# Will this change to a Trainium2 kernel pass its check?

The kernel runs 4 model parts in a row (aimv2, gmlpb, mamba370, rnnt) on the 8 cores of one Trainium2 chip. It is written with Tile and Bass and kept as a source tree under src/, which a build step joins into one file. The check builds it, runs it in the instruction-level simulator with the race detector on, and compares the outputs with a reference. The source before the change passes.

## The change

~~~diff
--- a/src/aimv2/dense.py
+++ b/src/aimv2/dense.py
@@ -9,7 +9,7 @@
 from src.gmlpb.loads import constants
 from src.mamba370 import weights
 EARLY = 4
-ISSUE = {1: "down01", 2: "win1", 4: "win2", 5: "down10"}
+ISSUE = {1: "win2", 2: "wout1"}
 def dense(k):
     nc = k.nc
     with section(k, "aimv2_dense"):
@@ -20,14 +20,14 @@
                 offset.row_sum(k, sums, 4 * h + c)
             k.stream.release(f"wp{h}", *sums.at[f"WS{4 * h + 3}"])
         diagonal = offset.diagonal(k, sums)
-        k.stream.issue("wzv")
+        k.stream.issue("down00")
         rows = constants(k, k.io[0])
         own.last_sums()
         own.sums(0)
         own.last_root()
         c = own.sums(1)
         k.pe.hold(nc.sync, c)
-        k.stream.issue("wpg")
+        k.stream.issue("down02")
         ready = [own.last_turn(k.bank[6])]
         own.root()
         for lane, c in ready:
@@ -35,15 +35,12 @@
         gate_up.ahead(k, 0, (k.bank[0], k.bank[1]))
         ready += own.turn((k.bank[7], k.bank[6]))
         gate_up.ahead(k, 1, (k.bank[2], k.bank[3]))
-        k.stream.take(nc.vector)
         nc.scalar.preload_act_table_set(SILU)
         def behind(g):
             if g in ISSUE:
                 k.stream.issue(ISSUE[g])
             if g == 1:
-                weights.halves(k)
-            if 2 <= g <= 4:
-                weights.fold(k, g - 2)
+                weights.half_taps(k)
         ready = gate_up.gate_up(k, ready, behind)
         nc.scalar.preload_act_table_set(LN_EXP)
         k.act(nc.scalar.activation(k["hf"][:], k["spread"][:, vectors.A_LOG], ACT.Exp))
@@ -79,7 +76,7 @@
         pairs = (k.bank[6], k.bank[4]), seconds[0:2]
         sums = gate_up.later(k, 0, pairs[0])
         k.pe.hold(nc.sync, sums[1])
-        k.stream.issue("wout1")
+        k.stream.issue("down10")
         gelued = list(dense_in.gelu_first(k, counts, banks))
         k.act.hold(nc.tensor, done[1])
         gate_up.later(k, 1, pairs[1], 0, EARLY)
--- a/src/common/vectors.py
+++ b/src/common/vectors.py
@@ -17,7 +17,7 @@
     "prow": (RECV + 8704, [128, 768], BF16),
     "hf": (CONST + 4352, [128, 4], F32),
     "h0": (CONST + 1664, [SEQ, 512], BF16),
-    "ghalf": (CONST + 4640, [128, 4], F32),
+    "arrived": (CONST + 4640, [1, 4], F32),
 }
 def column(k, name, n):
     return k["cols"][:, FIRST[name]:FIRST[name] + n]
--- a/src/gmlpb/dense_out.py
+++ b/src/gmlpb/dense_out.py
@@ -1,9 +1,10 @@
 from src.aimv2 import gate_up
-from src.aimv2.down import first_part, rest_out, rest_sums
+from src.aimv2.down import first_part
 from src.common.dims import ABC, ALU, LN_EXP
-from src.common.pe import Feed, warm
+from src.common.pe import warm
 from src.common.section import behind, finished, section
-from src.gmlpb.spatial import FIRST, LOADED
+from src.gmlpb.spatial import FIRST
+from src.mamba370 import weights
 from src.mamba370.own import norm_in, turned
 from src.rnnt import drive, loop
 def dense_out(k):
@@ -12,6 +13,7 @@
         nc.scalar.preload_act_table_set(LN_EXP)
         prod, y, out = k["prod"], k["y1"], k.bank[4]
         u, row = k["uT"], slice(96, 97)
+        gains = weights.gains(k)
         k.stream.ready(nc.tensor, "wout0", "wout1")
         nc.tensor.matmul(out[0:ABC, :], k["ones"][row, 0:ABC], k["brow"][row, 0:512], start=True, stop=False)
         for g in range(3):
@@ -22,6 +24,10 @@
                 for i in range(2):
                     half = slice(64 * i, 64 * i + 64)
                     dve.hold(nc.tensor, dve(nc.vector.tensor_tensor(prod[half, tiles], k["recv3_1"][half].rearrange("p (j i) t -> p i j t", i=2)[:, i], u[half, tiles], ALU.mult)))
+            if g == 0:
+                dve.hold(nc.sync)
+                k.stream.issue("wzv")
+                k.stream.take(nc.vector)
             for t in range(4 * g, 4 * g + 4):
                 mm = nc.tensor.matmul(out[0:ABC, :], prod[:, t, :], k[f"wout{t // 6}"][:, t % 6, :], start=False, stop=t == 11)
         c = pe(mm)
@@ -38,18 +44,30 @@
         finished(k, "y1T", (k.act, copied))
         multiplied = gate_up.later_mul(k, 1, (k.bank[5], k.bank[7]))
         finished(k, "hid", (dve, multiplied))
+        k.pool.hold(nc.tensor, gains)
+        vector, scalar = (nc.vector, dve), (nc.scalar, k.act)
+        folded = weights.fold(k, "pg", (k.bank[2], k.bank[4]), (scalar, vector))
+        dve.hold(nc.tensor, sent)
+        folded.append(weights.fold_dt(k, k.bank[0], *scalar))
+        k.stream.release("wpg", pe, pe.n)
+        dve.hold(nc.tensor, multiplied)
+        folded += weights.fold(k, "val", (k.bank[5], k.bank[7]), (scalar, vector))
         dve.hold(nc.vector, multiplied)
         first_part(k, k.bank[FIRST], summed)
+        for lane, c in folded[0:2]:
+            lane.hold(nc.tensor, c)
+        folded += weights.fold(k, "z", (k.bank[2], k.bank[4]), (scalar, scalar))
+        k.stream.release("wzv", pe, pe.n)
+        finished(k, "gdiag", (pe, pe.n))
+        finished(k, "wf", *folded)
         loop.first(k, k.bank[3])
         drive.bias_columns(k)
-        dve.hold(nc.tensor, multiplied)
-        rest = Feed(rest_sums(k, k.bank[2], 0, LOADED))
-        rest.drain()
         summed = pe.n
-        last = warm(k, k.bank[4], 1)
+        last = warm(k, k.bank[6], 1)
         k.pool(nc.gpsimd.memset(k["pre"][:, :, 0:4], 0.0))
-        rest_out(k, k.bank[2], summed, "x1_1")
-        finished(k, [f"bank{b}" for b in (0, 1, 2, 3, 5, FIRST, 7)], (pe, summed), (dve, dve.n), (k.act, copied))
-        finished(k, "bank4", (pe, last))
+        for b, at in zip((2, 4, 0, 5, 7, 2, 4), folded, strict=True):
+            finished(k, f"bank{b}", (pe, summed), at)
+        finished(k, ["bank1", "bank3"], (pe, summed), (dve, dve.n), (k.act, copied))
+        finished(k, "bank6", (pe, last), (dve, dve.n))
         behind(k)
 
--- a/src/mamba370/loads.py
+++ b/src/mamba370/loads.py
@@ -10,6 +10,6 @@
     return lambda k: [(ALL, k.ins["mamba370_w_o"][1024 * h:1024 * h + 1024, 0:512].rearrange("(k p) n -> p k n", p=128))]
 def _own(k):
     return [(ALL, k.ins["mamba370_w_o"][bass.ds(k.core * 256, 256), 512:1024].rearrange("(f p) n -> p f n", p=128))]
-W_IN = [("wzv", [128, 2, 8, 256], _zv), ("wpg", [128, 8, 260], _pg), ("wf", [128, 4, 772], None)]
+W_IN = [("wpg", [128, 8, 260], _pg), ("wzv", [128, 2, 8, 256], _zv), ("wf", [128, 4, 772], None)]
 W_OUT = [*[(f"mwo{h}", [128, 8, 512], _out(h)) for h in range(2)], ("mwos", [128, 2, 512], _own)]
 
--- a/src/mamba370/plan.py
+++ b/src/mamba370/plan.py
@@ -3,6 +3,7 @@
 from src.common.dims import AB, BF16, CORES, F32
 from src.mamba370.config import DIM, T
 PLAN = {
+    "gdiag": (W + 59136, [128, 8, 128], BF16),
     "dtap": (W + 41856, [128, 16, 128], BF16),
     "dskip": (W + 45952, [128, 2, 128], BF16),
     "hn": (W + 16896, [AB, 512], BF16),
--- a/src/mamba370/sequence.py
+++ b/src/mamba370/sequence.py
@@ -109,7 +109,7 @@
             part.out(t, *(act if t % 2 else dve))
         k.pe.hold(nc.sync, opened)
         k.stream.issue("rin1")
-        left.take(6)
+        left.take(7)
         finished(k, ["bank3", "bank4", "bank6"], (k.pe, opened))
         finished(k, "bank0", (k.pe, k.pe.n))
         for t, b in enumerate((5, 1, 2, 7)):
--- a/src/mamba370/weights.py
+++ b/src/mamba370/weights.py
@@ -1,22 +1,37 @@
 from src.common.dims import ALU
 from src.common.vectors import SKIP, column
-def halves(k):
+PARTS = {"z": 0, "val": 256, "pg": 512}
+def half_taps(k):
     taps = column(k, "taps", 16)
     k.dve.hold(k.nc.vector)
     k.dve(k.nc.vector.tensor_scalar(taps, taps, 0.5, None, ALU.mult))
-    k.dve(k.nc.vector.tensor_scalar(k["ghalf"][:], column(k, "mamba370_g_a", 8)[:, 4:8], 0.5, None, ALU.mult))
-def fold(k, part):
-    nc, dve, wf, cols = k.nc, k.dve, k["wf"], column(k, "mamba370_g_a", 8)
-    name, src, n = ("wpg", k["wpg"], 260) if part == 2 else ("wzv", k["wzv"][:, part], 256)
-    k.stream.ready(nc.vector, name)
-    lo, g, half = 256 * part, k["ghalf"][:] if part == 0 else cols[:, 4:8], (0.5, ALU.mult) if part == 0 else (None,)
+def gains(k):
+    shape, g = [128, 8, 128], column(k, "mamba370_g_a", 8)
+    return k.pool(k.nc.gpsimd.tensor_tensor(k["gdiag"][:], k["ident"][:].unsqueeze(1).to_broadcast(shape), g.unsqueeze(2).to_broadcast(shape), ALU.mult))
+def _source(k, part):
+    return ("wpg", k["wpg"]) if part == "pg" else ("wzv", k["wzv"][:, part == "val"])
+def _copy(k, out, src, engine, lane, scale):
+    if engine is k.nc.scalar:
+        return lane, lane(engine.mul(out, src, scale))
+    return lane, lane(engine.tensor_scalar(out, src, scale, None, ALU.mult))
+def fold(k, part, banks, engines):
+    nc, out, lo = k.nc, [], PARTS[part]
+    name, src = _source(k, part)
+    k.stream.ready(nc.tensor, name)
+    for n, (bank, at) in enumerate(zip(banks, engines, strict=True)):
+        for i in range(2):
+            for half in (2 * n + i, 2 * n + i + 4):
+                last = nc.tensor.matmul(bank[:, 256 * i:256 * i + 256], k["gdiag"][:, half, :], src[:, half, 0:256], start=half < 4, stop=half >= 4)
+        k.pe.hold(at[0], k.pe(last))
+        out.append(_copy(k, k["wf"][:, 2 * n:2 * n + 2, lo:lo + 256], bank[:].rearrange("p (i f) -> p i f", i=2), *at, 0.5 if part == "z" else 1.0))
+    return out
+def fold_dt(k, bank, engine, lane):
+    nc = k.nc
     for kt in range(4):
-        last = nc.vector.tensor_scalar(wf[:, kt, lo:lo + n], src[:, kt, 0:n], cols[:, kt:kt + 1], half[0], ALU.mult, *half[1:])
-    dve(last)
-    dve.hold(nc.vector)
-    for kt in range(4):
-        last = nc.vector.scalar_tensor_tensor(wf[:, kt, lo:lo + n], src[:, kt + 4, 0:n], g[:, kt:kt + 1], wf[:, kt, lo:lo + n], ALU.mult, ALU.add)
-    k.stream.release(name, dve, dve(last), last=part > 0)
+        for half in (kt, kt + 4):
+            last = nc.tensor.matmul(bank[:, 4 * kt:4 * kt + 4], k["gdiag"][:, half, :], k["wpg"][:, half, 256:260], start=half < 4, stop=half >= 4)
+    k.pe.hold(engine, k.pe(last))
+    return _copy(k, k["wf"][:, :, 768:772], bank[:, 0:16].rearrange("p (t h) -> p t h", t=4), engine, lane, 1.0)
 def tap_diagonals(k):
     nc = k.nc
     for j in range(16):
--- a/src/rnnt/last.py
+++ b/src/rnnt/last.py
@@ -2,16 +2,15 @@
 from src.common.dims import LN_EXP, SIGMOID
 from src.common.pe import Feed
 from src.common.section import behind, finished, section
-from src.gmlpb.spatial import LOADED
 from src.mamba370 import own
 from src.rnnt import drive, loop, mlp
 LOADS = {0: "rup0", 2: "rup1", 3: "rdn0", 5: "rdn1"}
-FIRST = (2, 1, 0, 0, 0, 0, 0, 0, 0, 0)
-REST = (0, 0, 1, 1, 1, 0, 1, 1, 1, 1)
+FIRST = (1, 1, 0, 0, 0, 0, 0, 0, 0, 0)
+REST = (1, 1, 1, 1, 1, 1, 1, 1, 1, 2)
 def last(k):
     nc = k.nc
     with section(k, "last"):
-        rest = Feed(rest_sums(k, k.bank[5], LOADED, 22))
+        rest = Feed(rest_sums(k, k.bank[5], 0, 22))
         padded = k.pool(nc.gpsimd.memset(k["trC"][:], 0.0))
         gained = own.gained(k)
         product = Feed(own.w_out(k, gained, k.bank[2]))
--- a/src/schedule.py
+++ b/src/schedule.py
@@ -10,17 +10,17 @@
 from src.mamba370.sequence import sequence
 from src.rnnt.last import last
 from src.rnnt import loads as rnnt_loads
-LOADS = [*gmlpb_loads.POSITION, *aimv2_loads.FIRST, *mamba_loads.W_IN, *aimv2_loads.DOWN[0],
-         *gmlpb_loads.W_IN, gmlpb_loads.W_OUT[0], aimv2_loads.DOWN[1][0], gmlpb_loads.W_OUT[1], aimv2_loads.DOWN[1][1], mamba_loads.W_OUT[2], aimv2_loads.DOWN[1][2],
+LOADS = [*gmlpb_loads.POSITION, *aimv2_loads.FIRST, *aimv2_loads.DOWN[0], *gmlpb_loads.W_IN, *gmlpb_loads.W_OUT, aimv2_loads.DOWN[1][0],
+         *mamba_loads.W_IN, aimv2_loads.DOWN[1][1], mamba_loads.W_OUT[2], aimv2_loads.DOWN[1][2],
          *mamba_loads.W_OUT[:2], *rnnt_loads.GATES[2:], *rnnt_loads.GATES[:2], *rnnt_loads.DENSE]
 SLOT = [*range(14), 1,
         0, 2, 3,
-        4, 5, 6,
-        7, 0, 2, 14,
-        8, 10, 9,
-        0, 11, 13, 12,
-        2, 7, 1, 14,
-        10, 3, 13, 12, 0]
+        4, 5, 6, 14, 7,
+        8, 9, 4, 5,
+        6, 10, 11,
+        12, 13,
+        1, 7, 14, 9,
+        10, 5, 13, 12, 4]
 def run(k):
     attention(k)
     turn = "R e S t -> S e R t"
@@ -31,11 +31,11 @@
     exchange.send(k, *[(k[f"recv3_{q}"][:], k[f"send3_{q}"][:], "R f S t -> S f R t") for q in range(2)])
     dense_out(k)
     exchange.send(k, (k["recv4"][:], k["send4"][:], "R p q l -> S p R q l"))
-    arrived = k.nc.gpsimd.tensor_copy(k["ghalf"][0:1, 0:1], k["recv4"][0:1, 0, 0, 0:1])
+    arrived = k.nc.gpsimd.tensor_copy(k["arrived"][0:1, 0:1], k["recv4"][0:1, 0, 0, 0:1])
     early = outputs.gather_early(k, arrived)
     sequence(k)
     exchange.send(k, *[(k[f"recv5_{f}"][:], k[f"send5_{f}"][:], "R p S l -> S p R l") for f in range(2)])
-    arrived = k.nc.gpsimd.tensor_copy(k["ghalf"][0:1, 1:2], k["recv5_1"][0:1, 0, 0:1])
+    arrived = k.nc.gpsimd.tensor_copy(k["arrived"][0:1, 1:2], k["recv5_1"][0:1, 0, 0:1])
     with k.tc.issue_after(arrived.ins):
         exchange.send(k, *[(k[f"recvb_{i}"][:], k[f"sendb_{i}"][:], "R p S q l -> S p R q l") for i in range(2)])
     outputs.store_early(k, *early)
~~~

## Review

The change moves the fold of the Mamba input weights from the vector engine to matmuls in dense_out. What does src/gmlpb/dense_out.py hold before the change?

~~~text
$ cat -n src/gmlpb/dense_out.py | sed -n '1,60p'
1	from src.aimv2 import gate_up
2	from src.aimv2.down import first_part, rest_out, rest_sums
3	from src.common.dims import ABC, ALU, LN_EXP
4	from src.common.pe import Feed, warm
5	from src.common.section import behind, finished, section
6	from src.gmlpb.spatial import FIRST, LOADED
7	from src.mamba370.own import norm_in, turned
8	from src.rnnt import drive, loop
9	def dense_out(k):
10	    nc, pe, dve = k.nc, k.pe, k.dve
11	    with section(k, "gmlpb_out"):
12	        nc.scalar.preload_act_table_set(LN_EXP)
13	        prod, y, out = k["prod"], k["y1"], k.bank[4]
14	        u, row = k["uT"], slice(96, 97)
15	        k.stream.ready(nc.tensor, "wout0", "wout1")
16	        nc.tensor.matmul(out[0:ABC, :], k["ones"][row, 0:ABC], k["brow"][row, 0:512], start=True, stop=False)
17	        for g in range(3):
18	            tiles = slice(4 * g, 4 * g + 4)
19	            if g < 2:
20	                dve.hold(nc.tensor, dve(nc.vector.tensor_tensor(prod[:, tiles], k["recv3_0"][:, tiles], u[:, tiles], ALU.mult)))
21	            else:
22	                for i in range(2):
23	                    half = slice(64 * i, 64 * i + 64)
24	                    dve.hold(nc.tensor, dve(nc.vector.tensor_tensor(prod[half, tiles], k["recv3_1"][half].rearrange("p (j i) t -> p i j t", i=2)[:, i], u[half, tiles], ALU.mult)))
25	            for t in range(4 * g, 4 * g + 4):
26	                mm = nc.tensor.matmul(out[0:ABC, :], prod[:, t, :], k[f"wout{t // 6}"][:, t % 6, :], start=False, stop=t == 11)
27	        c = pe(mm)
28	        for h in range(2):
29	            k.stream.release(f"wout{h}", pe, c)
30	        pe.hold(nc.vector, c)
31	        added = dve(nc.vector.tensor_tensor(y[:], out[0:ABC, :], k["y0_0"][:, 0:512], ALU.add))
32	        finished(k, "y1", (dve, added))
33	        k.first.drain()
34	        summed = pe.n
35	        sent = norm_in(k, added, k.bank[0])
36	        finished(k, "send4", (dve, sent))
37	        copied = turned(k, added, k.bank[1])
38	        finished(k, "y1T", (k.act, copied))
39	        multiplied = gate_up.later_mul(k, 1, (k.bank[5], k.bank[7]))
40	        finished(k, "hid", (dve, multiplied))
41	        dve.hold(nc.vector, multiplied)
42	        first_part(k, k.bank[FIRST], summed)
43	        loop.first(k, k.bank[3])
44	        drive.bias_columns(k)
45	        dve.hold(nc.tensor, multiplied)
46	        rest = Feed(rest_sums(k, k.bank[2], 0, LOADED))
47	        rest.drain()
48	        summed = pe.n
49	        last = warm(k, k.bank[4], 1)
50	        k.pool(nc.gpsimd.memset(k["pre"][:, :, 0:4], 0.0))
51	        rest_out(k, k.bank[2], summed, "x1_1")
52	        finished(k, [f"bank{b}" for b in (0, 1, 2, 3, 5, FIRST, 7)], (pe, summed), (dve, dve.n), (k.act, copied))
53	        finished(k, "bank4", (pe, last))
54	        behind(k)
~~~

The changed sequence section takes seven instead of six from its left feed. What does src/mamba370/sequence.py issue and read?

~~~text
$ cat -n src/mamba370/sequence.py | sed -n '1,80p'
1	from src.aimv2.down import first_pieces
2	from src.common.dims import LN_EXP
3	from src.common.lanes import Steps
4	from src.common.pe import Feed
5	from src.common.section import behind, finished, section
6	from src.gmlpb.spatial import LOADED
7	from src.mamba370 import link, steps
8	from src.mamba370.mix import Mix
9	from src.mamba370.partial import Partial
10	from src.mamba370.project import Project, in_order
11	from src.rnnt import drive, loop
12	from src.rnnt.loads import biases
13	EXP = "exp_and_others"
14	def sequence(k):
15	    nc, bank = k.nc, k.bank
16	    act, dve = (nc.scalar, k.act), (nc.vector, k.dve)
17	    with section(k, "mamba_sequence"):
18	        s = Steps(k)
19	        p, mix, part = Project(k, s), Mix(k, s, bank[5:7]), Partial(k, s)
20	        in_order(k, s)
21	        s.need(nc.sync, "in4")
22	        k.stream.issue("rin0")
23	        rows = biases(k, k.io[0])
24	        p.dense("3", bank[1])
25	        steps.sizes(k, s, bank[7])
26	        part.gain()
27	        p.evac("3", *dve)
28	        p.dense("2", bank[2])
29	        steps.logs(k, s, bank[7])
30	        nc.scalar.preload_act_table_set(EXP)
31	        p.dense("0", bank[0])
32	        p.evac("2", *dve)
33	        steps.softplus(k, s)
34	        steps.run(k, s, bank[7])
35	        p.dense("1", bank[1], "E3")
36	        p.evac("0", *act)
37	        steps.parts(k, s, bank[7])
38	        steps.rows(k, s, bank[7])
39	        p.evac("1", *act)
40	        p.conv("2", bank[3])
41	        steps.rows_out(k, s, bank[7])
42	        p.conv("3", bank[4])
43	        p.tanh("2")
44	        mix.spread(0)
45	        p.silu("2")
46	        mix.spread(1)
47	        p.tanh("3")
48	        mix.cut(0)
49	        p.conv("1", bank[3], "U2")
50	        p.silu("3")
51	        mix.near(0)
52	        mix.cut(1)
53	        p.conv("0", bank[4], "U3")
54	        p.tanh("1")
55	        mix.near(1)
56	        link.links(k, s, [bank[2], bank[0], bank[7]])
57	        p.silu("1")
58	        p.tanh("0")
59	        p.dense("z1", bank[1], "E1")
60	        link.diagonal(k, s)
61	        mix.far(0)
62	        p.silu("0")
63	        link.behind(k, s)
64	        mix.acc = bank[3:5]
65	        mix.spread(2)
66	        mix.skip(0, "U1")
67	        link.turn_values(k, s, bank[7], "behind")
68	        mix.far(1)
69	        mix.cut(2)
70	        mix.join(0)
71	        mix.spread(3)
72	        mix.skip(1, "U0")
73	        p.dense("z0", bank[2], "behind")
74	        k.stream.release("wf", k.pe, k.pe.n)
75	        p.tanh("z1")
76	        link.values(k, s, bank[7])
77	        mix.near(2)
78	        mix.product(0)
79	        mix.cut(3)
80	        mix.join(1)
~~~

The rest part of the down projection leaves dense_out and is read wholly in last. How does src/aimv2/down.py sum, release and split pieces?

~~~text
$ cat -n src/aimv2/down.py | sed -n '1,80p'
1	from src.common.dims import ABC, ALU, D
2	from src.common.pe import Feed
3	from src.common.section import finished
4	TILES = 22
5	def first_pieces(k, n, bank, lo=0, hi=TILES, cols=slice(0, 512), late=(TILES, 0)):
6	    nc = k.nc
7	    for f in range(lo, hi):
8	        if f == late[0]:
9	            k.dve.hold(nc.tensor, late[1])
10	        k.stream.ready(nc.tensor, f"down{n}{f // 8}")
11	        last = nc.tensor.matmul(bank[0:ABC, cols], k["hid"][:, f, 0:ABC], k[f"down{n}{f // 8}"][:, f % 8, cols], start=f == lo, stop=f == hi - 1)
12	        if f == hi - 1:
13	            k.pe(last)
14	        yield
15	def first_sums(k, *args, **kwargs):
16	    Feed(first_pieces(k, *args, **kwargs)).drain()
17	    return k.pe.n
18	def first_part(k, bank, count):
19	    k.pe.hold(k.nc.vector, count)
20	    finished(k, ["x1_0", "x1p"], (k.dve, k.dve(k.nc.vector.tensor_tensor(k["x1p"][:], bank[0:ABC, :], k["x1_0"][:, 512:1024], ALU.add))))
21	def first_out(k, n, bank, cols=slice(0, 512), count=None):
22	    k.pe.hold(k.nc.vector, count)
23	    place = slice(512 * n + cols.start, 512 * n + cols.stop)
24	    x = k["x1p"][:, cols] if n else k["x1_0"][:, place]
25	    c = k.dve(k.nc.vector.tensor_tensor(k["y0_0"][:, place], bank[0:ABC, cols], x, ALU.add))
26	    finished(k, "y0_0", (k.dve, c))
27	    return c
28	def rest_sums(k, bank, lo, hi):
29	    nc = k.nc
30	    for f in range(lo, hi):
31	        for n in range(2):
32	            k.stream.ready(nc.tensor, f"down{n}{f // 8}")
33	            last = nc.tensor.matmul(bank[D * n:D * n + D, :], k["hid"][:, f, ABC:ABC + D], k[f"down{n}{f // 8}"][:, f % 8, :], start=f == lo, stop=f == hi - 1)
34	        if f == hi - 1:
35	            k.pe(last)
36	        if f % 2:
37	            yield
38	def release(k, *pieces):
39	    for j in pieces:
40	        for n in range(2):
41	            k.stream.release(f"down{n}{j}", k.pe, k.pe.n)
42	def rest_out(k, bank, count, name):
43	    k.pe.hold(k.nc.vector, count)
44	    finished(k, name, (k.dve, k.dve(k.nc.vector.tensor_tensor(k[name][:], bank[:], k["x1_1"][:], ALU.add))))
~~~

FIRST and LOADED come from src/gmlpb/spatial.py, which runs between dense and dense_out. What does that section hold on each bank and what does it feed?

~~~text
$ cat -n src/gmlpb/spatial.py | sed -n '1,70p'
1	from src.aimv2 import gate_up
2	from src.aimv2.dense import EARLY
3	from src.aimv2.down import first_pieces
4	from src.common.dims import ALU
5	from src.common.pe import Feed
6	from src.common.section import behind, finished, section
7	from src.gmlpb.config import RUNS, parts
8	BANKS = (0, 3, 1, 2)
9	FIRST = 6
10	LOADED = 8
11	def spatial(k):
12	    nc, pe = k.nc, k.pe
13	    with section(k, "gmlpb_spatial"):
14	        recv, wposT = k["recv2"], k["wposT"]
15	        copied = []
16	        for q in range(2):
17	            for th in range(2):
18	                ps = k.bank[BANKS[2 * q + th]]
19	                for r in range(RUNS):
20	                    for rows, cols in parts(q):
21	                        mm = nc.tensor.matmul(ps[rows, 0:384], recv[:, r, cols], wposT[:, r, 384 * th:384 * th + 384], start=r == 0, stop=r == RUNS - 1)
22	                pe.hold(nc.vector, pe(mm))
23	                out, off = (t.rearrange("p (c t) -> p c t", c=4) for t in (ps[:, 0:384], k["goff"][:, q, 384 * th:384 * th + 384]))
24	                copied.append((k.dve, k.dve(nc.vector.scalar_tensor_tensor(k[f"send3_{q}"][:, 4 * th:4 * th + 4, :], out, k["ucols"][:, 12 + q:13 + q], off, ALU.mult, ALU.add))))
25	        for q in range(2):
26	            finished(k, f"send3_{q}", copied[2 * q + 1])
27	        for b, c in zip(BANKS, copied):
28	            finished(k, f"bank{b}", c)
29	        pair = (k.bank[5], k.bank[7])
30	        sums = gate_up.later(k, 1, pair, EARLY)
31	        gate_up.later_tanh(k, 1, pair[0], sums[0])
32	        k.first = Feed(first_pieces(k, 1, k.bank[FIRST], 0, LOADED))
33	        k.first.take(3)
34	        finished(k, f"bank{FIRST}", (pe, sums[1]))
35	        behind(k)
~~~

The section last gets the complete rest sum with changed FIRST and REST steps. What does src/rnnt/last.py do with them?

~~~text
$ cat -n src/rnnt/last.py | sed -n '1,80p'
1	from src.aimv2.down import first_out, release, rest_out, rest_sums
2	from src.common.dims import LN_EXP, SIGMOID
3	from src.common.pe import Feed
4	from src.common.section import behind, finished, section
5	from src.gmlpb.spatial import LOADED
6	from src.mamba370 import own
7	from src.rnnt import drive, loop, mlp
8	LOADS = {0: "rup0", 2: "rup1", 3: "rdn0", 5: "rdn1"}
9	FIRST = (2, 1, 0, 0, 0, 0, 0, 0, 0, 0)
10	REST = (0, 0, 1, 1, 1, 0, 1, 1, 1, 1)
11	def last(k):
12	    nc = k.nc
13	    with section(k, "last"):
14	        rest = Feed(rest_sums(k, k.bank[5], LOADED, 22))
15	        padded = k.pool(nc.gpsimd.memset(k["trC"][:], 0.0))
16	        gained = own.gained(k)
17	        product = Feed(own.w_out(k, gained, k.bank[2]))
18	        product.take()
19	        own.squares(k, gained, 0, k.bank[1])
20	        product.take()
21	        scale = own.scale(k, own.squares(k, gained, 1, k.bank[1]), k.bank[1])
22	        product.drain()
23	        summed = k.pe.n
24	        k.first.take(2)
25	        nc.scalar.preload_act_table_set(SIGMOID)
26	        ready = own.add(k, scale, k.bank[2], summed, "y2T0")
27	        driven = drive.drive(k, ready)
28	        k.pool.hold(nc.vector, padded)
29	        at = {}
30	        def between(i):
31	            if i in LOADS:
32	                k.pe.hold(nc.sync)
33	                k.stream.issue(LOADS[i])
34	            if i in (0, 7):
35	                at["rows"] = own.rows(k, at.get("second", ready), k.bank[2], f"y2T{i // 7}")
36	            if i in (5, 6):
37	                at["sums"] = own.add_up(k, i - 5, k.bank[1])
38	            k.first.take(FIRST[i])
39	            if sum(FIRST[:i + 1]) == sum(FIRST) and "first" not in at:
40	                k.first.drain()
41	                at["first"] = k.pe.n
42	            rest.take(REST[i])
43	            if i == 9:
44	                at["rest"] = k.pe.n
45	                release(k, 0, 1, 2)
46	            if i == 8:
47	                mlp.early(k, ready)
48	        def after(i):
49	            if i in (0, 7):
50	                own.rows_out(k, at["rows"], k.bank[2], i // 7)
51	            if i == 2:
52	                first_out(k, 1, k.bank[0], count=at["first"])
53	            if i == 6:
54	                at["second"] = own.add(k, scale, k.bank[1], at["sums"], "y2T1")
55	            if i == 9:
56	                rest_out(k, k.bank[5], at["rest"], "y0_1")
57	        end = loop.loop(k, driven, between, after)
58	        nc.scalar.preload_act_table_set(LN_EXP)
59	        end = mlp.mlp(k, end)
60	        finished(k, "y3", (k.dve, end))
61	        behind(k)
~~~

The sequence section continues after line 80 with left.take and rin1, which the change touches. Which counts and banks stand at its end?

~~~text
$ cat -n src/mamba370/sequence.py | sed -n '80,125p'
80	        mix.join(1)
81	        mix.far(2)
82	        mix.product(1)
83	        p.silu("z1")
84	        p.tanh("z0")
85	        mix.near(3)
86	        mix.join(2)
87	        mix.far(3)
88	        mix.product(2)
89	        p.silu("z0")
90	        mix.finish(0)
91	        nc.scalar.preload_act_table_set(LN_EXP)
92	        s.need(nc.tensor, "behind")
93	        k.first = left = Feed(first_pieces(k, 1, bank[0], LOADED))
94	        left.take(3)
95	        for t in range(4):
96	            part.product(t, 0)
97	        mix.join(3)
98	        mix.product(3)
99	        s.need(nc.tensor, "F0", "X3")
100	        drive.biases(k, "rz")
101	        loop.early(k, loop.R, loop.Z)
102	        mix.finish(1)
103	        s.need(nc.tensor, "F1")
104	        drive.biases(k, "n")
105	        loop.early(k, loop.N)
106	        opened = k.pe.n
107	        for t in range(4):
108	            part.product(t, 1)
109	            part.out(t, *(act if t % 2 else dve))
110	        k.pe.hold(nc.sync, opened)
111	        k.stream.issue("rin1")
112	        left.take(6)
113	        finished(k, ["bank3", "bank4", "bank6"], (k.pe, opened))
114	        finished(k, "bank0", (k.pe, k.pe.n))
115	        for t, b in enumerate((5, 1, 2, 7)):
116	            finished(k, f"bank{b}", s.at[f"O{t}"])
117	        finished(k, ["dtap", "dskip"], s.at["K1"])
118	        finished(k, "gfull", s.at["wo"])
119	        finished(k, "pre", s.at["C0"])
120	        finished(k, "u", s.at["K1"])
121	        finished(k, [f"th{n}" for n in range(4)], s.at["Uz0"])
122	        finished(k, "bmd", (k.io[0], rows))
123	        for f in range(2):
124	            finished(k, f"send5_{f}", s.at[f"F{f}"])
125	            finished(k, f"sendb_{f}", s.at[f"O{2 * f}"], s.at[f"O{2 * f + 1}"])
~~~

The lines show 14 yields in first_pieces and 11 in rest_sums, which the changed takes (3, 7, 2, 1, 1 and a REST sum of 11) match. Hazard list: (a) warm now writes bank6, which first_part reads on the vector engine; (b) banks 2, 4, 0, 5 and 7 reused by the fold; (c) gdiag bytes. Does loop.first make the tensor engine wait for the vector engine?

~~~text
$ cat -n src/rnnt/loop.py | sed -n '1,64p'
1	from src.common.dims import A, ACT, ALU, SEQ, STEPS
2	from src.common.pe import flip, mm
3	from src.rnnt import drive
4	R, N, Z = 3, 4, 6
5	BACK = ((R, 0), (N, 2), (Z, 1))
6	def _sums(k, bank, i):
7	    if bank == N:
8	        return k.bank[N][:, 4 * A + 4 * SEQ * i:4 * A + 4 * SEQ * (i + 1)].rearrange("p (t b) -> p t b", t=4)
9	    return _slot(drive.sums(k, bank), i)
10	def _slot(t, i):
11	    return t[:, :, SEQ * i:SEQ * i + SEQ]
12	def _back(k, bank, gate, state, i):
13	    out = _sums(k, bank, i)
14	    for t in range(4):
15	        for kt in range(4):
16	            last = mm(k, out[:, t], k[f"rback{kt // 2}"][:, kt % 2, gate, 128 * t:128 * t + 128], state[:, kt, :], False, kt == 3)
17	    return k.pe(last)
18	def first(k, bank):
19	    nc, dve = k.nc, k.dve
20	    view, c = flip(k, bank, k["h0"][:], SEQ, 4)
21	    k.pe.hold(nc.vector, c)
22	    dve(nc.vector.tensor_copy(k["h0T"][:], view))
23	    return dve(nc.vector.tensor_copy(k["state0"][:], view))
24	def early(k, *banks):
25	    k.stream.ready(k.nc.tensor, "rback0", "rback1")
26	    for bank, gate in BACK:
27	        if bank in banks:
28	            _back(k, bank, gate, k["h0T"], 0)
29	def loop(k, driven, between, after):
30	    nc, pe, act, dve = k.nc, k.pe, k.act, k.dve
31	    rg, zg, ng, rn, rn2, gap, part = (k[n] for n in ("rg", "zg", "ng", "rn", "rn2", "gap", "part"))
32	    done, moved = {R: driven["r"], N: driven["n"], Z: driven["z"]}, 0
33	    for i in range(STEPS):
34	        old, new = k[f"state{i % 2}"], k[f"state{1 - i % 2}"]
35	        if i:
36	            dve.hold(nc.tensor, moved)
37	            done = {bank: _back(k, bank, gate, _slot(k["trC"], i - 1), i) for bank, gate in BACK}
38	        pe.hold(nc.scalar, done[R])
39	        c = act(nc.scalar.activation(rg[:], _sums(k, R, i), ACT.Sigmoid))
40	        act.hold(nc.vector, c)
41	        pe.hold(nc.vector, done[N])
42	        dve(nc.vector.tensor_tensor(rn[:], rg[:], _sums(k, N, i), ALU.mult))
43	        dve.hold(nc.vector)
44	        c = dve(nc.vector.tensor_tensor(rn2[:], rn[:], _slot(drive.sums(k, N), i), ALU.add))
45	        dve.hold(nc.scalar, c)
46	        c = act(nc.scalar.activation(ng[:], rn2[:], ACT.Tanh))
47	        pe.hold(nc.scalar, done[Z])
48	        read = act(nc.scalar.activation(zg[:], _sums(k, Z, i), ACT.Sigmoid))
49	        act.hold(nc.vector, c)
50	        dve(nc.vector.tensor_tensor(gap[:], old[:], ng[:], ALU.subtract))
51	        act.hold(nc.vector, read)
52	        dve.hold(nc.vector)
53	        dve(nc.vector.tensor_tensor(part[:], zg[:], gap[:], ALU.mult))
54	        dve.hold(nc.vector)
55	        moved = dve(nc.vector.tensor_tensor(_slot(k["trC"], i), ng[:], part[:], ALU.add))
56	        if i + 1 < STEPS:
57	            dve(nc.vector.tensor_tensor(new[:], ng[:], part[:], ALU.add))
58	        between(i)
59	        after(i)
60	    for h in range(2):
61	        k.stream.release(f"rback{h}", pe, pe.n)
62	    return moved
~~~

The line k.pool.hold(nc.tensor, gains) stands once, before the first fold, and the copies of the fold count on the engine lanes passed to it. What do warm, flip and Feed in src/common/pe.py write, and with which waits?

~~~text
$ cat -n src/common/pe.py | sed -n '1,50p'
1	from src.common.dims import ALU, BF16
2	def mm(k, out, lhsT, rhs, start, stop=False):
3	    return k.nc.tensor.matmul(out, lhsT, rhs, start=start, stop=stop, skip_group_check=True)
4	def flip(k, bank, src, n, tiles, width=128):
5	    step = 1024 // tiles
6	    ps = bank[:].bitcast(BF16).rearrange("p (t n) -> p t n", n=step)
7	    for t in range(tiles):
8	        last = k.nc.tensor.transpose(ps[0:width, t, 0:n], src[:, width * t:width * t + width], k["ident"][0:n, 0:n])
9	    return ps[0:width, :, 0:n], k.pe(last)
10	def flip_out(k, out, view, count, cols=None):
11	    k.pe.hold(k.nc.vector, count)
12	    if cols is None:
13	        return k.dve(k.nc.vector.tensor_copy(out, view))
14	    tiles = view.shape[1]
15	    for t in range(tiles):
16	        c = k.dve(k.nc.vector.tensor_scalar(out[:, t, :], view[:, t, :], cols[:, t:t + 1], cols[:, tiles + t:tiles + t + 1], ALU.mult, ALU.add))
17	    return c
18	class Feed:
19	    def __init__(self, *pieces):
20	        self.queue = list(pieces)
21	    def add(self, *pieces):
22	        self.queue += pieces
23	    def take(self, n=1):
24	        for i in range(n):
25	            while self.queue:
26	                try:
27	                    next(self.queue[0])
28	                    break
29	                except StopIteration:
30	                    self.queue.pop(0)
31	            else:
32	                return i
33	        return n
34	    def drain(self):
35	        while self.take():
36	            pass
37	def warm(k, bank, n, columns=512):
38	    for _ in range(n):
39	        last = k.nc.tensor.matmul(bank[:, 0:columns], k["ones"][:], k["ones"][:, 0:1].to_broadcast([128, columns]), start=True, stop=True)
40	    return k.pe(last)
~~~

drive.bias_columns stands between first_part and warm in the changed section. Which waits does it add for the tensor engine?

~~~text
$ cat -n src/rnnt/drive.py | sed -n '1,45p'
1	from src.common.dims import A
2	from src.common.pe import mm
3	from src.common.vectors import column
4	GATES = (("r", 0, 3), ("n", 2, 4), ("z", 1, 6))
5	def sums(k, bank):
6	    return k.bank[bank][:, 0:4 * A].rearrange("p (t a) -> p t a", t=4)
7	def biases(k, names):
8	    for name, gate, bank in GATES:
9	        if name in names:
10	            mm(k, sums(k, bank), k["ident"][:], k["rbias"][:, 4 * gate:4 * gate + 4].unsqueeze(2).to_broadcast([128, 4, A]), True)
11	def bias_columns(k):
12	    return k.dve(k.nc.vector.tensor_copy(k["rbias"][:], column(k, "rnnt_b_in", 12)))
13	def drive(k, ready):
14	    nc, pe, xT = k.nc, k.pe, k["y2T0"]
15	    k.stream.ready(nc.tensor, "rin0", "rin1")
16	    k.dve.hold(nc.tensor, ready)
17	    done = {}
18	    for name, gate, bank in GATES:
19	        out = sums(k, bank)
20	        for t in range(4):
21	            for kt in range(4):
22	                last = mm(k, out[:, t], k[f"rin{kt // 2}"][:, kt % 2, gate, 128 * t:128 * t + 128], xT[:, kt, 0:A], False, kt == 3)
23	        done[name] = pe(last)
24	    for h in range(2):
25	        k.stream.release(f"rin{h}", pe, pe.n)
26	    return done
~~~

The bytes W plus 59136 to 61184 must be free while dense_out runs. Which PLAN entries in src lie at W plus 50000 or higher?

~~~text
$ grep -rnE '\(W \+ (4[0-9]|5[0-9]|6[0-9])[0-9]{3}|"(hid|dth|dpart|x1p|x1_1|y0_1|scrap|eps|ones|garows)": |def (norm_in|turned)\b' src
src/aimv2/plan.py:12:    "garows": (W + 34400, [128, 8], BF16),
src/aimv2/plan.py:18:    **{f"xt{i}": (W + 45056 + 2048 * i, [128, DIM], BF16) for i in range(TILES)},
src/aimv2/plan.py:20:    **{f"pT{i}": (W + 45056 + 2560 * i, [128, TILES, 128], BF16) for i in range(NT)},
src/aimv2/plan.py:21:    "diag": (W + 52736, [128, 4, 128], BF16),
src/aimv2/plan.py:22:    "rb": (W + 53760, [128, 512], F32),
src/aimv2/plan.py:32:    "x1_1": (W + 4096, [128, 512], F32),
src/aimv2/plan.py:37:    "y0_1": (W + 14400, [128, 512], BF16),
src/aimv2/plan.py:39:    "hid": (W + 32768, [128, 22, OWN], BF16),
src/aimv2/plan.py:41:    "sg1": (W + 40768, [128, 3, OWN], BF16),
src/aimv2/plan.py:42:    "x1p": (W + 39808, [ABC, 512], F32),
src/aimv2/plan.py:43:    "dth": (W + 6144, [128, 5, D], BF16),
src/aimv2/plan.py:44:    "dpart": (W + 39808, [128, 5, D], F32),
src/aimv2/plan.py:45:    "xo_0": (W + 59136, [ABC, DIM], BF16),
src/aimv2/plan.py:46:    "xo_1": (W + 61184, [128, 512], BF16),
src/aimv2/attend.py:37:    def turned(self, t, h):
src/common/consts.py:5:    "ones": (CONST + 256, [128, 128], BF16),
src/common/consts.py:7:    "eps": (CONST + 2944, [128, 1], F32),
src/common/consts.py:9:    "scrap": (CONST + 5184, [128, 1], F32),
src/gmlpb/dense_in.py:13:def norm_in(k, pieces, bank):
src/gmlpb/plan.py:12:    "wdiag": (W + 62720, [ABC + 1, CORES, ABC], BF16),
src/gmlpb/plan.py:13:    "brow": (W + 47872, [128, HALF], BF16),
src/gmlpb/plan.py:14:    "gxn": (W + 50976, [ABC, DIM], BF16),
src/gmlpb/plan.py:15:    "ghT": (W + 52000, [128, 4, ABC], BF16),
src/gmlpb/plan.py:16:    "gstats": (W + 52768, [ABC, 32], F32),
src/gmlpb/plan.py:17:    "gv": (W + 52896, [ABC, HALF], BF16),
src/gmlpb/plan.py:18:    "send3_0": (W + 52896, [128, CORES, ABC], BF16),
src/gmlpb/plan.py:19:    "send3_1": (W + 54432, [128, CORES, ABC], BF16),
src/gmlpb/plan.py:20:    "prod": (W + 55968, [128, TILES, ABC], BF16),
src/gmlpb/plan.py:21:    "gvn": (W + 59040, [ABC, HALF], BF16),
src/gmlpb/plan.py:22:    "uT": (W + 62112, [128, TILES, ABC], BF16),
src/mamba370/plan.py:6:    "dtap": (W + 41856, [128, 16, 128], BF16),
src/mamba370/plan.py:7:    "dskip": (W + 45952, [128, 2, 128], BF16),
src/mamba370/plan.py:11:    "mstats": (W + 64896, [128, 8], F32),
src/mamba370/plan.py:20:    "run3": (W + 47872, [12, T], BF16),
src/mamba370/plan.py:21:    "runc": (W + 51968, [128, 4, 4], F32),
src/mamba370/plan.py:22:    "dtc": (W + 52032, [128, 4, 4], F32),
src/mamba370/plan.py:23:    "vd": (W + 52096, [128, 4, 4, 64], BF16),
src/mamba370/plan.py:24:    "gt": (W + 54144, [128, 1280], BF16),
src/mamba370/plan.py:25:    "fd0": (W + 56704, [128, 1280], BF16),
src/mamba370/plan.py:27:    "lt0": (W + 59264, [128, 1280], BF16),
(59 lines in all)
~~~

In src/rnnt/loop.py lines 18 to 23, src/common/pe.py lines 4 to 9 and 37 to 40, and src/rnnt/drive.py lines 11 to 12 no tensor-engine wait appears, so warm on bank6 looks unordered after first_part. Does a hold with a count wait for that count alone?

~~~text
$ cat -n src/common/lanes.py | sed -n '1,60p'
1	class Lane:
2	    def __init__(self, tc, name):
3	        self.sem, self.n, self.seen = tc.alloc_semaphore(name), 0, {}
4	    def restart(self):
5	        self.n, self.seen = 0, {}
6	    def __call__(self, inst, by=1):
7	        inst.then_inc(self.sem, by)
8	        self.n += by
9	        return self.n
10	    def dma(self, inst):
11	        return self(inst, 16)
12	    def hold(self, engine, count=None):
13	        count = self.n if count is None else count
14	        if count > self.seen.get(engine.engine, 0):
15	            engine.wait_ge(self.sem, count)
16	            self.seen[engine.engine] = count
17	class Ring:
18	    def __init__(self, items):
19	        self.items, self.turn = list(items), -1
20	        self.credit = [None] * len(self.items)
21	    def take(self, *engines):
22	        self.turn += 1
23	        credit = self.credit[self.turn % len(self.items)]
24	        for lane, count in credit or ():
25	            for engine in engines:
26	                lane.hold(engine, count)
27	        return self.items[self.turn % len(self.items)]
28	    def give(self, *credit):
29	        self.credit[self.turn % len(self.items)] = credit
30	class Steps:
31	    def __init__(self, k):
32	        self.k, self.at, self.reader = k, {}, {}
33	    def need(self, engine, *names):
34	        for name in names:
35	            lane, count = self.at[name]
36	            lane.hold(engine, count)
37	    def mark(self, name, lane, inst):
38	        self.at[name] = (lane, lane(inst))
39	    def take(self, engine, buffer, reader):
40	        if buffer in self.reader:
41	            self.need(engine, self.reader[buffer])
42	        self.reader[buffer] = reader
~~~

Lane.hold waits for the given count alone. Does the check report the tensor-engine write of bank6 by warm against the vector-engine read in first_part?

## Verdict

1. The change folds the Mamba weights by matmul in dense_out, reorders loads and slots, and moves warm from bank4 to bank6.
2. Counts: first_pieces yields 14 (3+7+2+1+1); rest_sums yields 11, the sum of REST.
3. gdiag lies at W+59136 to W+61184, between prod and uT. gvn overlaps it but belongs to earlier sections; its cross-section order was not read and likely holds.
4. Banks 5 and 7 wait for multiplied, bank0 for sent, and the second use of banks 2 and 4 for folded[0:2].
5. Bank6: first_part reads it on the vector engine. Before, warm wrote bank4 and nothing wrote bank6 again in the section. Now warm writes bank6.
6. The last vector count held on the tensor engine is that of folded[1], issued before first_part. flip, bias_columns and warm add no tensor wait, and lanes.py lines 12 to 16 wait for the given count alone. The final finished orders later sections, not this write.
7. The bank6 race weighs most and likely fires.

Forecast: data race.

## The check

~~~text
tile_stack_aimv2_gmlpb_mamba370_rnnt.py: 51 modules, 2299 lines
E   concourse.bass_interp.WorkerRaceCondition: Worker process crashed during simulation: 1 (exit code 1), 3 (exit code 1), 4 (exit code 1), 5 (exit code 1), 6 (exit code 1), 7 (exit code 1), 8 (exit code 1)
E   Worker 1 raised bass_rust.PsumBankConflict: PSUM bank conflict (core 0): DVE READ(bank6) and the earlier PE WRITE(bank6) both use PSUM bank 6, partitions 0-31, and nothing orders them: the earlier instruction is PE instruction #1413 and engine DVE is only synchronized with PE instructions through #1400. Two engines may not access one 2048-byte PSUM bank within the same 32-partition quadrant at the same time, reads included and whether or not their bytes overlap (here partitions 0-127 on PE and 0-95 on DVE): the bank is one single-ported RAM per partition and the hardware does not arbitrate. On trn2 the NEFF runs to completion and NRT reports TRAINIUM_NC_ERROR_TYPE_PSUM_COLLISION (NRT_EXEC_COMPLETED_WITH_ERR, code 1004), a colliding read can return corrupted data and a colliding Activation or DVE write is mostly dropped; measured for every pairing of a PE write, an Activation read or write and a DVE read or write in one block, clean across quadrants and across banks. Order the two with a semaphore wait, or put them on different banks. (neuron-cc's scheduler fences such pairs, in a
E   Prior Instruction I-2723 :  PE Matmult out=[dt.float32@bank6_set:[[512, 128], [1, 512]]] in=[dt.bfloat16@timed_kernel/ones_99_set:[[128, 128], [0, 512]], dt.bfloat16@timed_kernel/ones_99_set:[[128, 128], [1, 128]]] start_tensor_calc=True stop_tensor_calc=True tile_size=(128, 128) tile_position=(0, 0)  update:S[pe]++1 layer=timed_kernel
E   Current Instruction I-2697 : DVE TensorTensor wait:S[dve]>=149 out=[dt.float32@timed_kernel/x1p_2696_set:[[512, 96], [1, 512]]] in=[dt.float32@bank6_set:[[512, 96], [1, 512]], dt.float32@timed_kernel/x1_0_1449_set+512:[[1024, 96], [1, 512]]] op=AluOpType.add  update:S[dve]++1 layer=timed_kernel
E   Prior WRITE AP: PhysicalAccessPattern(ap=[[512, 128], [1, 512]], offset=0, dtype=dt.float32, dynamic_ap_info=None, memref='bank6', memsetref='bank6_set', shape_register=None, bass_ap=None)
E   Current READ AP: PhysicalAccessPattern(ap=[[512, 96], [1, 512]], offset=0, dtype=dt.float32, dynamic_ap_info=None, memref='bank6', memsetref='bank6_set', shape_register=None, bass_ap=None)
E   Prior Instruction Traceback:
E     File "test_sim_stack_aimv2_gmlpb_mamba370_rnnt.py", line 1161, in test_tile_stack_aimv2_gmlpb_mamba370_rnnt
E       _rtest()
E     File "test_sim_stack_aimv2_gmlpb_mamba370_rnnt.py", line 867, in test_tile_stack_aimv2_gmlpb_mamba370_rnnt
E       _ret = tile_stack_aimv2_gmlpb_mamba370_rnnt_kernel(tc, ins, outs)
E     File "src/main.py:26, in tile_stack_aimv2_gmlpb_mamba370_rnnt_kernel
E       schedule__run(k)
E     File "src/schedule.py:32, in schedule__run
E       gmlpb_dense_out__dense_out(k)
E     File "src/gmlpb/dense_out.py:66, in gmlpb_dense_out__dense_out
E       last = common_pe__warm(k, k.bank[6], 1)
E     File "src/common/pe.py:39, in common_pe__warm
E       last = k.nc.tensor.matmul(bank[:, 0:columns], k["ones"][:], k["ones"][:, 0:1].to_broadcast([128, columns]), start=True, stop=True)
E   Current Instruction Traceback:
E     File "test_sim_stack_aimv2_gmlpb_mamba370_rnnt.py", line 1161, in test_tile_stack_aimv2_gmlpb_mamba370_rnnt
E       _rtest()
E     File "test_sim_stack_aimv2_gmlpb_mamba370_rnnt.py", line 867, in test_tile_stack_aimv2_gmlpb_mamba370_rnnt
E       _ret = tile_stack_aimv2_gmlpb_mamba370_rnnt_kernel(tc, ins, outs)
E     File "src/main.py:26, in tile_stack_aimv2_gmlpb_mamba370_rnnt_kernel
E       schedule__run(k)
E     File "src/schedule.py:32, in schedule__run
E       gmlpb_dense_out__dense_out(k)
E     File "src/gmlpb/dense_out.py:56, in gmlpb_dense_out__dense_out
E       aimv2_down__first_part(k, k.bank[gmlpb_spatial__FIRST], summed)
E     File "src/aimv2/down.py:20, in aimv2_down__first_part
E       common_section__finished(k, ["x1_0", "x1p"], (k.dve, k.dve(k.nc.vector.tensor_tensor(k["x1p"][:], bank[0:common_dims__ABC, :], k["x1_0"][:, 512:1024], common_dims__ALU.add))))
E   (The other workers' errors are in this exception's `raised`, and on stderr.)
1 failed
~~~

## Finding the cause

The message confirms bank6: the warm matmul is PE instruction 1413 while DVE is synchronized with PE through 1400. A tensor wait before warm is one way to order the two, and the other fold banks should be sound too. Do norm_in and turned in src/mamba370/own.py make the tensor engine wait for the read of bank4 before the fold writes it?

~~~text
$ cat -n src/mamba370/own.py | sed -n '1,36p'
1	from src.common.dims import AB, ACT, ALU, BF16, CORES
2	from src.common.pe import flip, flip_out, mm
3	from src.common.norms import rstd
4	from src.common.section import finished
5	from src.common.vectors import column
6	from src.mamba370.config import INNER
7	def norm_in(k, ready, bank):
8	    nc, dve, act, y, st = k.nc, k.dve, k.act, k["y1"], k["mstats"]
9	    dve.hold(nc.vector, ready)
10	    c = dve(nc.vector.scalar_tensor_tensor(k["mjunk"][:], y[0:AB, :], 1 / 512, y[0:AB, :], ALU.mult, ALU.mult, accum_out=st[0:AB, 0:1]))
11	    act.hold(nc.vector, rstd(k, st[0:AB, 1:2], st[0:AB, 0:1], [(dve, c)]))
12	    c = dve(nc.vector.tensor_scalar(k["hn"][:], y[0:AB, :], st[0:AB, 1:2], None, ALU.mult))
13	    dve.hold(nc.tensor, c)
14	    view, c = flip(k, bank, k["hn"][:], AB, 4)
15	    return flip_out(k, k["send4"][:], view, c)
16	def turned(k, ready, bank):
17	    k.dve.hold(k.nc.tensor, ready)
18	    view, c = flip(k, bank, k["y1"][0:AB, :], AB, 4)
19	    k.pe.hold(k.nc.scalar, c)
20	    return k.act(k.nc.scalar.copy(k["y1T"][:], view))
21	def gained(k):
22	    nc, out = k.nc, []
23	    for f in range(2):
24	        m = k[f"recv5_{f}"]
25	        c = k.dve(nc.vector.tensor_tensor(k["mg"][:, f], m[:], k["gfull"][:, f], ALU.mult))
26	        out.append((c, k.act(nc.scalar.activation(k["sq"][:, f], m[:], ACT.Square))))
27	    return out
28	def squares(k, ready, f, bank):
29	    k.act.hold(k.nc.tensor, ready[f][1])
30	    for c in range(CORES):
31	        last = mm(k, bank[:, 0:AB], k["ones"][:], k["sq"][:, f, c, :], f == c == 0, f == 1 and c == CORES - 1)
32	    return k.pe(last)
33	def scale(k, count, bank):
34	    return rstd(k, k["mrs"][:], bank[:, 0:AB], [(k.pe, count)], 1 / INNER)
35	def w_out(k, ready, bank):
36	    out = _tiles(bank)
~~~

The bank6 conflict is between lines 56 and 66 of the changed src/gmlpb/dense_out.py. What stands on those lines, and which vector work lies between them?

~~~text
$ cat -n src/gmlpb/dense_out.py | sed -n '36,74p'
36	        pe.hold(nc.vector, c)
37	        added = dve(nc.vector.tensor_tensor(y[:], out[0:ABC, :], k["y0_0"][:, 0:512], ALU.add))
38	        finished(k, "y1", (dve, added))
39	        k.first.drain()
40	        summed = pe.n
41	        sent = norm_in(k, added, k.bank[0])
42	        finished(k, "send4", (dve, sent))
43	        copied = turned(k, added, k.bank[1])
44	        finished(k, "y1T", (k.act, copied))
45	        multiplied = gate_up.later_mul(k, 1, (k.bank[5], k.bank[7]))
46	        finished(k, "hid", (dve, multiplied))
47	        k.pool.hold(nc.tensor, gains)
48	        vector, scalar = (nc.vector, dve), (nc.scalar, k.act)
49	        folded = weights.fold(k, "pg", (k.bank[2], k.bank[4]), (scalar, vector))
50	        dve.hold(nc.tensor, sent)
51	        folded.append(weights.fold_dt(k, k.bank[0], *scalar))
52	        k.stream.release("wpg", pe, pe.n)
53	        dve.hold(nc.tensor, multiplied)
54	        folded += weights.fold(k, "val", (k.bank[5], k.bank[7]), (scalar, vector))
55	        dve.hold(nc.vector, multiplied)
56	        first_part(k, k.bank[FIRST], summed)
57	        for lane, c in folded[0:2]:
58	            lane.hold(nc.tensor, c)
59	        folded += weights.fold(k, "z", (k.bank[2], k.bank[4]), (scalar, scalar))
60	        k.stream.release("wzv", pe, pe.n)
61	        finished(k, "gdiag", (pe, pe.n))
62	        finished(k, "wf", *folded)
63	        loop.first(k, k.bank[3])
64	        drive.bias_columns(k)
65	        summed = pe.n
66	        last = warm(k, k.bank[6], 1)
67	        k.pool(nc.gpsimd.memset(k["pre"][:, :, 0:4], 0.0))
68	        for b, at in zip((2, 4, 0, 5, 7, 2, 4), folded, strict=True):
69	            finished(k, f"bank{b}", (pe, summed), at)
70	        finished(k, ["bank1", "bank3"], (pe, summed), (dve, dve.n), (k.act, copied))
71	        finished(k, "bank6", (pe, last), (dve, dve.n))
72	        behind(k)
~~~

Line 13 of src/mamba370/own.py holds the tensor engine on the hn product, issued after added, so bank4 is safe for the fold. Between lines 56 and 66 of src/gmlpb/dense_out.py no tensor wait reaches first_part. Does a wait on the count of first_part just before warm clear the conflict?

The message names bank6: DVE instruction I-2697, the addition of first_part (src/aimv2/down.py line 20, called at src/gmlpb/dense_out.py line 56), reads what PE Matmult I-2723 of warm (line 66) may write, and nothing orders the two. The last vector count held on the tensor engine before warm is that of folded[1] at lines 57 and 58, the copy out of bank4 issued before first_part. The z fold, flip in loop.first and bias_columns add no tensor wait on the vector lane. In the run the PE had written at instruction 1413 before the read. The change set it off by moving warm from bank4, now holding fold results, to bank6.

~~~diff
--- a/src/gmlpb/dense_out.py
+++ b/src/gmlpb/dense_out.py
@@ -54,6 +54,7 @@
         folded += weights.fold(k, "val", (k.bank[5], k.bank[7]), (scalar, vector))
         dve.hold(nc.vector, multiplied)
         first_part(k, k.bank[FIRST], summed)
+        parted = dve.n
         for lane, c in folded[0:2]:
             lane.hold(nc.tensor, c)
         folded += weights.fold(k, "z", (k.bank[2], k.bank[4]), (scalar, scalar))
@@ -63,6 +64,7 @@
         loop.first(k, k.bank[3])
         drive.bias_columns(k)
         summed = pe.n
+        dve.hold(nc.tensor, parted)
         last = warm(k, k.bank[6], 1)
         k.pool(nc.gpsimd.memset(k["pre"][:, :, 0:4], 0.0))
         for b, at in zip((2, 4, 0, 5, 7, 2, 4), folded, strict=True):
~~~

The PE waits for the vector count of first_part before the warm matmul, so the bank6 conflict should be gone. No cycle arises, because first_part waits for PE work issued before warm. The kernel likely passes; a further hazard in later sections is possible but was not seen.

~~~text
tile_stack_aimv2_gmlpb_mamba370_rnnt.py: 51 modules, 2301 lines
Relative error of output 0 in the simulator: 3.613e-03
Relative error of output 1 in the simulator: 5.555e-03
Relative error of output 2 in the simulator: 7.331e-03
Relative error of output 3 in the simulator: 8.584e-03
1 passed
~~~

The fix was run again with one part left out at a time (lines of the changed kernel):
- src/gmlpb/dense_out.py:57: needed; without it: E   NameError: name 'parted' is not defined
- src/gmlpb/dense_out.py:66: needed; without it: E   concourse.bass_interp.WorkerRaceCondition: Worker process crashed during simulation: 1 (exit code 1), 2 (exit code 1), 3 (exit code 1), 4 (exit code 1), 5 (exit code 1), 6 (exit code 1), 7 (exit c

## Why

In src/gmlpb/dense_out.py the change moved the matmul of warm from bank4 to bank6, which the vector addition of first_part (src/aimv2/down.py line 20) reads. The last vector count held on the tensor engine before warm was that of folded[1], issued before first_part; the z fold, the flip in loop.first and bias_columns added no later vector wait. The run stopped with WorkerRaceCondition, naming a PsumBankConflict between that DVE read and the earlier PE write. With dve.hold(nc.tensor, parted) before warm the kernel passed, and without that line the run raised WorkerRaceCondition again.

In dense_out, warm held where the tensor engine had first waited for a vector count at or past the addition reading its bank, as with bank4 before the change and bank6 after the fix, and failed where the count waited for preceded that addition.

Read before the verdict: src/gmlpb/dense_out.py:1-60, src/mamba370/sequence.py:1-80, src/aimv2/down.py:1-80, src/gmlpb/spatial.py:1-70, src/rnnt/last.py:1-80, src/mamba370/sequence.py:80-125, src/rnnt/loop.py:1-64, src/common/pe.py:1-50, src/rnnt/drive.py:1-45, src/common/lanes.py:1-60.
